# Will this change to a Trainium2 kernel pass its check?

The kernel runs 3 model parts in a row (pe, gru, lumina) on the 8 cores of one Trainium2 chip. It is written with Tile and Bass and kept as a source tree under src/, which a build step joins into one file. The check builds it, runs it in the instruction-level simulator with the race detector on, and compares the outputs with a reference. The source before the change passes.

## The change

~~~diff
--- a/src/common/banks.py
+++ b/src/common/banks.py
@@ -48,7 +48,7 @@
     ("rows1_early", (3,), "l_wo", "l_wo", ()),
     ("l_norm", (3, 4), "l_wo", "l_wo", ("rows1_early",)),
     ("down_late", (5,), "l_wo", "l_wo", ()),
-    ("shift2", (6,), "l_wo", "l_wo", ("part",)),
+    ("shift2", (6, 1), "l_wo", "l_wo", ("part",)),
     ("warm_wo2", (6,), "l_wo", "l_wo", ("part", "shift2")),
     ("rows0_late", (7,), "l_wo", "l_wo", ("sum",)),
     ("gate", (0, 2, 3, 5), "l_ff", "l_ff", ()),
--- a/src/lumina/mlp.py
+++ b/src/lumina/mlp.py
@@ -3,19 +3,29 @@
 from src.lumina import mod, reduce
 from src.common.warm import warm
 from src.lumina.config import GATE_M, HC, INPUT_PARTS, KC, OWN, PARTS, TOKENS
-BANKS_GATE, BANKS_UP, BANKS_DOWN, BANKS_SUM, BANKS_ROWS, BANK_SHIFT = (banks.of(n) for n in ("gate", "gated", "part2", "sum2", "rows2", "shift2"))
+BANKS_GATE, BANKS_UP, BANKS_DOWN, BANKS_SUM, BANKS_ROWS, BANKS_SHIFT = (banks.of(n) for n in ("gate", "gated", "part2", "sum2", "rows2", "shift2"))
 AHEAD = 3
-def shift_columns(k, free):
-    nc, sb, ps = k.nc, k.sb, k.sb.bank(BANK_SHIFT)[:, 0 : 2 * HC]
+def shift_rows(k, free):
+    nc, sb, rows = k.nc, k.sb, []
     for pair in (*free, (k.dve, k.gains)):
         k.pe.after(*pair)
-    for i, (key, w) in enumerate((("l_gate", sb.l_w_gate), ("l_up", sb.l_w_up))):
-        for i_half in range(2):
-            k.stream.wait(k.pe, f"{key}{i_half}")
-        for j in range(HC):
-            for c in range(KC):
-                out = ps[:, HC * i + j : HC * i + j + 1]
-                inst = nc.tensor.matmul(out, lhsT=w[:, c, j * P : (j + 1) * P], rhs=sb.l_sh2[:, c : c + 1], start=(c == 0), stop=(c == KC - 1))
+    for i, (key, w, line, copy) in enumerate((("l_gate", sb.l_w_gate, k.act, nc.scalar.copy), ("l_up", sb.l_w_up, k.dve, nc.vector.tensor_copy))):
+        for part in range(2):
+            k.stream.wait(k.pe, f"{key}{part}")
+        ps = sb.bank(BANKS_SHIFT[i])
+        for c in range(KC):
+            j, lhs = c % 4, sb.l_sh2[:, c : c + 1].broadcast_to([P, 32])
+            inst = nc.tensor.matmul(ps[32 * j : 32 * j + 32], lhsT=lhs, rhs=w[:, c], start=c < 4, stop=c >= KC - 4, skip_group_check=True)
+        line.after(k.pe, k.pe.mark(inst))
+        rows.append((line, line.mark(copy(sb.l_srow[:, i], ps))))
+    return rows
+def shift_columns(k, rows):
+    nc, sb, ps = k.nc, k.sb, k.sb.bank(BANKS_SHIFT[0])[:, 0 : 2 * HC]
+    for pair in rows:
+        k.pe.after(*pair)
+    for n in range(2 * HC):
+        lhs = sb.l_srow[:, n // HC, n % HC * P : (n % HC + 1) * P]
+        inst = nc.tensor.matmul(ps[:, n : n + 1], lhsT=lhs, rhs=sb.k_32th[:, :], start=True, stop=True)
     k.dve.after(k.pe, k.pe.mark(inst))
     return k.dve.mark(nc.vector.tensor_copy(sb.l_bgu[:, :], ps))
 def hidden(k, shifted, past):
--- a/src/lumina/plan.py
+++ b/src/lumina/plan.py
@@ -62,6 +62,7 @@
     ("l_sh2", 1312, (P, 12), BF, "start", "end"),
     ("l_bgu", 1280, (P, 8), F32, "start", "end"),
     ("l_h2", V0 + 23296, (P, 12, 32), BF, "l_wo", "l_wo"),
+    ("l_srow", V0 + 24064, (P, 2, 512), BF, "l_wo", "l_wo"),
     ("l_hid", V0 + 24064, (P, 4, 256), BF, "l_ff", "l_down"),
     ("l_sg", V0 + 26112, (P, 2, 256), F32, "l_ff", "l_ff"),
     ("l_yt", V0 + 26112, (P, 12, 32), F32, "l_down", "end"),
--- a/src/schedule.py
+++ b/src/schedule.py
@@ -54,13 +54,14 @@
             early.keep()
             sixth.some(8)
             mark = early.rows()
-            shifted.append(mlp_of_lumina.shift_columns(k, free))
+            shifted.extend(mlp_of_lumina.shift_rows(k, free))
             k.pe.after(*mark)
             early_rows.append(mark)
         def send_rows(part, rows, *ready):
             k.x.to_first([y2[part].pieces(k, (0, rows, *ready))])
             y2[part].sent(k)
         x2 = lumina.middle(k, x, send_early, sixth.some)
+        shifts = mlp_of_lumina.shift_columns(k, shifted)
         mlp.output_chunk(k, y, 6, sixth.ps, sixth.mark)
         wide, narrow = mlp.late_rows(k, y, banks.of("rows0_late"))
         last_rows = (0, sb.pe_y0n[:, 0, 768:1024], (k.act, wide)), (8, sb.pe_y0n[0:32, 1, 768:1024], (k.act, narrow))
@@ -71,7 +72,7 @@
         tables.use(k, tables.SILU)
         y0.arrived(k, k.sp)
         k.x.arrived(k.sp, "h2b")
-        mlp_of_lumina.run(k, x2, shifted[0], (k.act, narrow), send_rows)
+        mlp_of_lumina.run(k, x2, shifts, (k.act, narrow), send_rows)
         k.x.departed(k.pool, k.x.so_far())
     y0.store(k, k.outs[0], slice(0, 768), (k.nc.sync,) * 2)
     with passage(k, "wide", (), (y1, y0_last)):
~~~

## Review

The diff moves the shift product of lumina/mlp.py into two stages called from schedule.py, with a row stage inside send_early and a column stage after lumina.middle. This look asks in which order the schedule issues the two stages and what runs between them.

~~~text
$ cat -n src/schedule.py | sed -n '1,80p'
1	from concourse import mybir
2	from src.common import banks, tables
3	from src.common.names import P
4	from src.common.results import Rows
5	from src.common.sections import passage
6	from src.common.warm import warm
7	from src.gru import layer as gru
8	from src.gru.output import rows as rows_of
9	from src.lumina import enter, fold, project
10	from src.lumina import layer as lumina
11	from src.lumina import mlp as mlp_of_lumina
12	from src.lumina.config import PARTS
13	from src.pe import layer as pe
14	from src.pe import mlp
15	def run(k):
16	    with k.tc.manual_schedule(engines={mybir.EngineType.SP}):
17	        stages(k)
18	def stages(k):
19	    sb = k.sb
20	    y0, y0_last, y1 = Rows(k, "y0", 10, 768), Rows(k, "y0_last", 10, 256), Rows(k, "y1", 6, 768)
21	    y2 = [Rows(k, f"y2{i}", 2, P * (chunks.stop - chunks.start)) for i, chunks in enumerate(PARTS)]
22	    with passage(k, "all", [row[0] for row in sb.rows], (y0,), (y1, y0_last, *y2)):
23	        y, entry, angles = pe.run(k)
24	        angles.spread(k)
25	        ones, folded, y0_rows = enter.blank(k), fold.Fold(k), mlp.RowsOf(k, y, banks.of("rows0"))
26	        weights = lumina.Late(k)
27	        g, late = gru.run(k, entry, weights.beside, folded, angles.make)
28	        x, free = enter.norm_and_send(k, g, late, lambda: y0_rows.turn(range(3)))
29	        weights.behind()
30	        folded.scale()
31	        folded.weights()
32	        last = rows_of(k, sb.l_xT[:, 0:6], (k.dve, x), banks.of("rows1_late"), sb.g_y1[:, 1], k.act)
33	        y0_rows.turn(range(3, 6))
34	        wide, narrow = y0_rows.copy(slice(0, 768))
35	        for line, mark in free:
36	            k.pe.after(line, mark)
37	        project.seed(k, folded, (0,))
38	        seventh = mlp.LateChunk(k, 7, banks.of("down_last"), [(k.act, last)])
39	        seventh.some(20)
40	        k.pe.after(k.act, narrow)
41	        project.seed(k, folded, (1,))
42	        blanked = enter.blank_rows(k)
43	        k.x.arrived(k.pool, "nall")
44	        wide_rows, narrow_rows = (0, sb.pe_y0n[:, 0, 0:768], (k.act, wide)), (8, sb.pe_y0n[0:32, 1, 0:768], (k.act, narrow))
45	        k.x.to_first([y0.pieces(k, wide_rows, narrow_rows), y1.pieces(k, (4, sb.g_y1[0:32, 1], (k.act, last)))])
46	        turns, v = project.run(k, folded, angles.mark, ones, seventh.some)
47	        early, shifted, early_rows = gru.Early(k, g), [], []
48	        k.pe.after(k.pool, blanked)
49	        mixed = lumina.weigh_heads(k, turns, v, early, lambda: mlp.output_chunk(k, y, 7, seventh.ps, seventh.mark))
50	        sixth = mlp.LateChunk(k, 6, banks.of("down_late"), [mixed[2]])
51	        def send_early():
52	            free = (k.act, k.act.n), (k.dve, k.dve.n)
53	            early.make()
54	            early.keep()
55	            sixth.some(8)
56	            mark = early.rows()
57	            shifted.append(mlp_of_lumina.shift_columns(k, free))
58	            k.pe.after(*mark)
59	            early_rows.append(mark)
60	        def send_rows(part, rows, *ready):
61	            k.x.to_first([y2[part].pieces(k, (0, rows, *ready))])
62	            y2[part].sent(k)
63	        x2 = lumina.middle(k, x, send_early, sixth.some)
64	        mlp.output_chunk(k, y, 6, sixth.ps, sixth.mark)
65	        wide, narrow = mlp.late_rows(k, y, banks.of("rows0_late"))
66	        last_rows = (0, sb.pe_y0n[:, 0, 768:1024], (k.act, wide)), (8, sb.pe_y0n[0:32, 1, 768:1024], (k.act, narrow))
67	        k.x.to_first([y0_last.pieces(k, *last_rows), y1.pieces(k, (0, sb.g_y1[0:64, 0], *early_rows))])
68	        for out in (y1, y0_last):
69	            out.sent(k)
70	        warm(k, banks.of("warm_wo2"), 10)
71	        tables.use(k, tables.SILU)
72	        y0.arrived(k, k.sp)
73	        k.x.arrived(k.sp, "h2b")
74	        mlp_of_lumina.run(k, x2, shifted[0], (k.act, narrow), send_rows)
75	        k.x.departed(k.pool, k.x.so_far())
76	    y0.store(k, k.outs[0], slice(0, 768), (k.nc.sync,) * 2)
77	    with passage(k, "wide", (), (y1, y0_last)):
78	        for out in (y1, y0_last):
79	            out.arrived(k, k.sp)
80	    y1.store(k, k.outs[1])
~~~

Lines 51 to 63 show the old shift product inside send_early, whose callback lumina.middle receives; the new columns would follow line 63, ahead of output_chunk 6 at line 64. This look asks how src/lumina/mlp.py shapes the weights, uses the marks and writes l_bgu.

~~~text
$ cat -n src/lumina/mlp.py | sed -n '1,80p'
1	from src.common import banks
2	from src.common.names import ACT, ALU, P
3	from src.lumina import mod, reduce
4	from src.common.warm import warm
5	from src.lumina.config import GATE_M, HC, INPUT_PARTS, KC, OWN, PARTS, TOKENS
6	BANKS_GATE, BANKS_UP, BANKS_DOWN, BANKS_SUM, BANKS_ROWS, BANK_SHIFT = (banks.of(n) for n in ("gate", "gated", "part2", "sum2", "rows2", "shift2"))
7	AHEAD = 3
8	def shift_columns(k, free):
9	    nc, sb, ps = k.nc, k.sb, k.sb.bank(BANK_SHIFT)[:, 0 : 2 * HC]
10	    for pair in (*free, (k.dve, k.gains)):
11	        k.pe.after(*pair)
12	    for i, (key, w) in enumerate((("l_gate", sb.l_w_gate), ("l_up", sb.l_w_up))):
13	        for i_half in range(2):
14	            k.stream.wait(k.pe, f"{key}{i_half}")
15	        for j in range(HC):
16	            for c in range(KC):
17	                out = ps[:, HC * i + j : HC * i + j + 1]
18	                inst = nc.tensor.matmul(out, lhsT=w[:, c, j * P : (j + 1) * P], rhs=sb.l_sh2[:, c : c + 1], start=(c == 0), stop=(c == KC - 1))
19	    k.dve.after(k.pe, k.pe.mark(inst))
20	    return k.dve.mark(nc.vector.tensor_copy(sb.l_bgu[:, :], ps))
21	def hidden(k, shifted, past):
22	    nc, sb = k.nc, k.sb
23	    hid, half = {}, INPUT_PARTS[0].stop
24	    root = sb.l_rsall[:, :, :].rearrange("p r t -> p (r t)")
25	    k.act.after(k.dve, shifted)
26	    k.dve.after(k.dve, shifted)
27	    def products(w, ps, j, chunks):
28	        for c in chunks:
29	            inst = nc.tensor.matmul(ps, lhsT=w[:, c, j * P : (j + 1) * P], rhs=sb.l_h2all[:, :, c], start=(c == 0), stop=(c == KC - 1), skip_group_check=True)
30	        return inst
31	    pairs = [(j, *(sb.bank(banks_of[j])[:, 0:TOKENS] for banks_of in (BANKS_GATE, BANKS_UP))) for j in range(HC)]
32	    k.x.arrived(k.pe, "h2a")
33	    for j, gate, up in pairs:
34	        products(sb.l_w_gate, gate, j, range(half))
35	        if j == HC // 2:
36	            k.pe.after(*past)
37	        products(sb.l_w_up, up, j, range(half))
38	    k.x.arrived(k.pe, "h2b")
39	    k.x.arrived(k.dve, "root")
40	    for j, gate, up in pairs:
41	        sg, u = sb.l_sg[:, j % 2], sb.l_u[:, j % 2]
42	        k.dve.after(k.pe, k.pe.mark(products(sb.l_w_gate, gate, j, range(half, KC))))
43	        k.dve.after(k.dve, hid.get(j - 2))
44	        k.act.after(k.dve, k.dve.mark(nc.vector.tensor_mul(sg, gate, root)))
45	        silu = k.act.mark(nc.scalar.activation(out=sg, in_=sg, func=ACT.Silu, bias=sb.l_bgu[:, j : j + 1], scale=1.0))
46	        k.dve.after(k.pe, k.pe.mark(products(sb.l_w_up, up, j, range(half, KC))))
47	        k.dve.chain(nc.vector.tensor_mul(u, up, root))
48	        k.dve.after(k.act, silu)
49	        bias = sb.l_bgu[:, HC + j : HC + j + 1]
50	        hid[j] = k.dve.mark(nc.vector.scalar_tensor_tensor(out=sb.l_hid[:, j], in0=u, scalar=bias, in1=sg, op0=ALU.add, op1=ALU.mult))
51	    return hid
52	def run(k, x2_mark, shifted, past, follow):
53	    nc, sb = k.nc, k.sb
54	    hid = hidden(k, shifted, past)
55	    k.send_free = k.x.so_far()
56	    k.stream.wait(k.pe, "l_down")
57	    spreads = []
58	    def product(m, j):
59	        k.pe.after(k.dve, hid[j])
60	        w, out = sb.l_w_down[:, j, m * P : (m + 1) * P], sb.bank(BANKS_DOWN[m % 4])[:, 0:TOKENS]
61	        return nc.tensor.matmul(out, lhsT=w, rhs=sb.l_hid[:, j], start=(j == 0), stop=(j == HC - 1))
62	    for m in range(AHEAD):
63	        for j in range(HC - 1):
64	            product(m, j)
65	    for m in range(KC):
66	        ps = sb.bank(BANKS_DOWN[m % 4])[:, 0:TOKENS]
67	        if m >= 4:
68	            k.pe.after(*spreads[m - 4])
69	        for j in range(HC - 1 if m < AHEAD else 0, HC):
70	            inst = product(m, j)
71	        spreads.append(reduce.spread(k, m, ps, k.pe.mark(inst)))
72	        reduce.send(k, "ff", spreads, "h2b")
73	    k.dve.after(k.dve, x2_mark)
74	    for spread in spreads[8:]:
75	        k.pe.after(*spread)
76	    warm(k, BANKS_ROWS[0], 6)
77	    sums = [part_sums(k, half, chunks) for half, chunks in enumerate(PARTS)]
78	    for half, chunks in enumerate(PARTS):
79	        follow(half, sb.l_yn[:, P * chunks.start : P * chunks.stop], *output(k, half, sums[half]))
80	def part_sums(k, half, chunks):
~~~

The schedule hunk places the row stage in the callback of lumina.middle and the column stage after middle, while the banks hunk gives shift2 bank 1 in addition. This look asks which names hold banks 6 and 1 in section l_wo and what each tuple field says about overlap.

~~~text
$ cat -n src/common/banks.py | sed -n '1,80p'
1	from src.common.stages import STAGES
2	ROWS = (
3	    ("tile", (0, 1), "start", "qkv", ()),
4	    ("q", (2,), "start", "qkv", ()),
5	    ("k", (3,), "start", "qkv", ()),
6	    ("pair", (4, 5), "start", "qkv", ()),
7	    ("v", (6,), "start", "qkv", ()),
8	    ("spare", (7,), "start", "qkv", ()),
9	    ("max", (0, 1, 2), "att", "att", ()),
10	    ("max_first", (1, 2, 3, 4), "att", "att", ("max",)),
11	    ("score", (3, 4, 5), "att", "att", ("max_first",)),
12	    ("out", (6, 7), "att", "att", ()),
13	    ("own", (1, 2), "att", "att", ("max", "max_first")),
14	    ("wo0", (0,), "att", "att", ("max",)),
15	    ("norm0", (1, 2), "att", "att", ("max", "max_first", "own")),
16	    ("wo1", (0,), "wo", "wo", ()),
17	    ("norm1", (1, 2), "wo", "wo", ()),
18	    ("up0", (3, 4, 0, 1), "wo", "up", ("wo1", "norm1")),
19	    ("wo2", (5,), "wo", "wo", ()),
20	    ("norm2", (6, 7), "wo", "wo", ()),
21	    ("up", (2, 5, 6, 7), "up", "up", ()),
22	    ("down", (0, 1, 2, 3), "down", "down", ()),
23	    ("rows0", (4, 7), "gru_out", "gru_out", ()),
24	    ("gate_rx", (0, 1), "gru", "gru", ()),
25	    ("gate_z", (2, 3), "gru", "gru", ()),
26	    ("gate_h", (4,), "gru", "gru", ()),
27	    ("state", (5, 6), "down", "gru", ()),
28	    ("warm_gru", (7,), "gru", "gru", ()),
29	    ("shift", (7, 3), "gru", "gru", ("gate_z", "warm_gru")),
30	    ("angles", (1,), "gru", "gru", ("gate_rx",)),
31	    ("late", (1, 3), "gru", "gru_out", ("gate_rx", "gate_z", "shift", "angles")),
32	    ("norm_x", (0, 2), "gru_out", "l_in", ()),
33	    ("rows1_late", (5,), "gru_out", "l_in", ()),
34	    ("down_last", (5,), "l_in", "l_qkv", ("rows1_late",)),
35	    ("warm_in", (3,), "l_in", "l_in", ()),
36	    ("pack", (0, 1, 2), "l_qkv", "l_qkv", ()),
37	    ("mean", (3, 4), "l_qkv", "l_qkv", ()),
38	    ("l_v", (6, 7), "l_qkv", "l_qkv", ()),
39	    ("l_score", (0, 1, 2), "l_att", "l_att", ()),
40	    ("l_max", (3, 4, 6), "l_att", "l_att", ()),
41	    ("l_out", (3, 4, 5), "l_att", "l_att", ("l_max",)),
42	    ("l_turn", (3, 4), "l_att", "l_att", ("l_max", "l_out")),
43	    ("l_row", (7, 2), "l_att", "l_att", ("l_score",)),
44	    ("warm_att", (7,), "l_att", "l_att", ("l_row",)),
45	    ("early", (7,), "l_att", "l_att", ("l_row", "warm_att")),
46	    ("part", (0, 1, 2, 6), "l_wo", "l_wo", ()),
47	    ("sum", (7, 0), "l_wo", "l_wo", ("part",)),
48	    ("rows1_early", (3,), "l_wo", "l_wo", ()),
49	    ("l_norm", (3, 4), "l_wo", "l_wo", ("rows1_early",)),
50	    ("down_late", (5,), "l_wo", "l_wo", ()),
51	    ("shift2", (6,), "l_wo", "l_wo", ("part",)),
52	    ("warm_wo2", (6,), "l_wo", "l_wo", ("part", "shift2")),
53	    ("rows0_late", (7,), "l_wo", "l_wo", ("sum",)),
54	    ("gate", (0, 2, 3, 5), "l_ff", "l_ff", ()),
55	    ("gated", (1, 6, 4, 7), "l_ff", "l_ff", ()),
56	    ("part2", (0, 1, 2, 6), "l_down", "l_down", ()),
57	    ("sum2", (3, 4, 2, 6), "l_down", "l_down", ("part2",)),
58	    ("rows2", (5, 7, 0, 1), "l_down", "l_down", ("part2",)),
59	)
60	def checked(rows):
61	    stage, table = STAGES.index, {}
62	    for i, (name, banks, first, last, _) in enumerate(rows):
63	        for other, others, a, b, _ in rows[:i]:
64	            meet = stage(first) <= stage(b) and stage(a) <= stage(last) and set(banks) & set(others)
65	            assert not meet or other in rows[i][4], (other, name)
66	        table[name] = banks
67	    return table
68	TABLE = checked(ROWS)
69	def of(name):
70	    banks = TABLE[name]
71	    return banks[0] if len(banks) == 1 else banks
~~~

The plan hunk places l_srow at V0 + 24064 in phase l_wo with shape (P, 2, 512) in BF. This look asks which other tiles of the lumina plan cover those bytes in that phase and how V0 is defined.

~~~text
$ cat -n src/lumina/plan.py | sed -n '1,80p'
1	from src.common.names import BF, F32, P
2	from src.pe.plan import A0, W_DN
3	W0 = 68608
4	V0 = 4096
5	L0, L1 = A0, A0 + 29184 + 18048
6	ROWS = (
7	    ("l_w_qkv", W0, (P, 12, 576), BF, "down", "l_qkv"),
8	    ("l_w_o", W0 + 13824, (P, 2, 1536), BF, "down", "l_wo"),
9	    ("l_w_mod", W_DN, (P, 12, 1152), BF, "start", "qkv"),
10	    ("l_w_gate", W0 + 47616, (P, 12, 512), BF, "gru", "l_ff"),
11	    ("l_w_up", W0 + 59904, (P, 12, 512), BF, "gru", "l_ff"),
12	    ("l_w_down", W0 + 72192, (P, 4, 1536), BF, "gru", "l_down"),
13	    ("l_silu", 3264, (P, 12), BF, "start", "wo"),
14	    ("l_modown", 3296, (P, 9), F32, "start", "gru"),
15	    ("l_mod", 3360, (P, 8, 9), F32, "start", "end"),
16	    ("l_g1", 3648, (P, 12), F32, "start", "end"),
17	    ("l_g2", 3712, (P, 12), F32, "start", "end"),
18	    ("l_th", 3776, (P, 12), F32, "start", "gru"),
19	    ("l_c0", 3872, (P, 12), F32, "start", "gru"),
20	    ("l_nT", L0 + 25856, (P, 6, 32), BF, "l_in", "l_in"),
21	    ("l_cx", L0 + 26240, (P, 6, 32), F32, "l_in", "l_in"),
22	    ("l_sqx", L0 + 27008, (P, 6, 32), BF, "l_in", "l_in"),
23	    ("l_rx", L0 + 27392, (P, 2, 32), F32, "l_in", "l_in"),
24	    ("l_nall", L0 + 7680, (P, 8, 6, 32), BF, "up", "l_qkv"),
25	    ("l_sh", 3936, (P, 12), BF, "start", "end"),
26	    ("l_brow", W0 + 22272, (P, 576), BF, "gru", "l_qkv"),
27	    ("l_f0", L0 + 5120, (P, 576), F32, "gru", "l_in"),
28	    ("l_f1", L0 + 10752, (P, 576), F32, "gru", "l_in"),
29	    ("l_f2", L0 + 13056, (P, 576), F32, "gru", "l_in"),
30	    ("l_f3", L0 + 15360, (P, 576), F32, "gru", "l_in"),
31	    ("l_f4", L0 + 52480, (P, 576), F32, "gru", "l_in"),
32	    ("l_f5", W0 + 19968, (P, 576), F32, "gru", "l_in"),
33	    ("l_xT", L1, (P, 12, 32), BF, "l_in", "l_wo"),
34	    ("l_angx", W0 + 84480, (P, 8, 2, 32, 2), BF, "gru", "l_in"),
35	    ("l_angn", L0 + 7424, (P, 2, 2, 32), BF, "up", "l_in"),
36	    ("l_cosT", W0 + 86784, (P, 256), BF, "gru", "l_qkv"),
37	    ("l_sinT", W0 + 87296, (P, 256), BF, "gru", "l_qkv"),
38	    ("l_recv", V0, (P, 8, 384), BF, "l_in", "l_down"),
39	    ("l_h2all", V0 + 6144, (P, 8, 12, 32), BF, "l_in", "l_ff"),
40	    ("l_sq", V0 + 18432, (P, 3, 256), BF, "l_qkv", "l_qkv"),
41	    ("l_rs", V0 + 19968, (P, 3, 256), F32, "l_qkv", "l_qkv"),
42	    ("l_ln", V0 + 23040, (P, 3, 256), F32, "l_qkv", "l_qkv"),
43	    ("l_qg", V0 + 26112, (P, 3, 256), BF, "l_qkv", "l_qkv"),
44	    ("l_t1", V0 + 27648, (P, 3, 256), BF, "l_qkv", "l_qkv"),
45	    ("l_t2", V0 + 29184, (P, 3, 256), BF, "l_qkv", "l_qkv"),
46	    ("l_qa", W_DN + 19456, (P, 3, 256), BF, "gru", "l_att"),
47	    ("l_ka", W_DN + 20992, (P, 3, 256), BF, "gru", "l_att"),
48	    ("l_va", W_DN + 22528, (P, 2, 3, 66), BF, "gru", "l_att"),
49	    ("l_PT", V0 + 35328, (P, 3, 2, 256), BF, "l_att", "l_att"),
50	    ("l_mixt", V0 + 38400, (P, 2, 192), BF, "l_att", "l_att"),
51	    ("l_rec", V0 + 40448, (P, 3, 2), F32, "l_att", "l_att"),
52	    ("l_m2", V0 + 42496, (P, 6), BF, "l_att", "l_att"),
53	    ("l_mix", V0 + 42528, (P, 2, 256), BF, "l_in", "l_wo"),
54	    ("l_send", V0 + 43552, (P, 8, 12, 32), BF, "l_wo", "l_down"),
55	    ("l_x2", V0 + 18432, (P, 12, 32), F32, "l_wo", "l_down"),
56	    ("l_x2b", V0 + 19968, (P, 12, 32), BF, "l_wo", "l_wo"),
57	    ("l_c", V0 + 20736, (P, 12, 32), F32, "l_wo", "l_wo"),
58	    ("l_sq2", V0 + 22272, (P, 12, 32), BF, "l_wo", "l_wo"),
59	    ("l_rstd", V0 + 23040, (P, 2, 32), F32, "l_wo", "l_wo"),
60	    ("l_rsall", V0 + 33536, (P, 8, 32), F32, "l_in", "l_ff"),
61	    ("l_u", V0 + 19968, (P, 2, 256), F32, "l_ff", "l_ff"),
62	    ("l_sh2", 1312, (P, 12), BF, "start", "end"),
63	    ("l_bgu", 1280, (P, 8), F32, "start", "end"),
64	    ("l_h2", V0 + 23296, (P, 12, 32), BF, "l_wo", "l_wo"),
65	    ("l_hid", V0 + 24064, (P, 4, 256), BF, "l_ff", "l_down"),
66	    ("l_sg", V0 + 26112, (P, 2, 256), F32, "l_ff", "l_ff"),
67	    ("l_yt", V0 + 26112, (P, 12, 32), F32, "l_down", "end"),
68	    ("l_y", V0 + 29696, (P, 12, 32), BF, "l_down", "end"),
69	    ("l_yn", V0 + 30464, (32, 1536), BF, "l_down", "end"),
70	)
~~~

The bank list has warm_wo2 on bank 6 after shift2. With the copy into l_bgu now moved past lumina.middle, this look asks where the banks and the helpers named around line 70 of src/schedule.py are defined.

~~~text
$ grep -rnE 'def (middle|warm|output_chunk|late_rows|after|mark|chain|wait|some|sent|spread|bank|departed|arrived|keep|to_first|weigh_heads|rows)\b|k_32th|"part"|"sum"|V0 \+|"l_norm"|send_early' src
src/pe/first.py:50:    def spread(self, i, *parts):
src/pe/norm.py:16:def rows(k, s, t):
src/pe/layer.py:63:    def keep(n, bank, mark):
src/pe/mlp.py:51:def output_chunk(k, y, m, ps, mark):
src/pe/mlp.py:80:    def some(self, count=HC):
src/pe/mlp.py:107:def late_rows(k, y, bank):
src/pe/attention.py:95:def keep(k, s, j):
src/gru/output.py:36:def rows(k, x, mark, bank, out, line):
src/gru/layer.py:43:    def keep(self):
src/gru/layer.py:47:    def rows(self):
src/gru/state.py:45:def keep(k, g, s):
src/schedule.py:51:        def send_early():
src/schedule.py:63:        x2 = lumina.middle(k, x, send_early, sixth.some)
src/common/warm.py:1:def warm(k, bank, count):
src/common/arena.py:31:    def bank(self, first, count=1):
src/common/banks.py:46:    ("part", (0, 1, 2, 6), "l_wo", "l_wo", ()),
src/common/banks.py:47:    ("sum", (7, 0), "l_wo", "l_wo", ("part",)),
src/common/banks.py:49:    ("l_norm", (3, 4), "l_wo", "l_wo", ("rows1_early",)),
src/common/banks.py:51:    ("shift2", (6,), "l_wo", "l_wo", ("part",)),
src/common/banks.py:52:    ("warm_wo2", (6,), "l_wo", "l_wo", ("part", "shift2")),
src/common/banks.py:53:    ("rows0_late", (7,), "l_wo", "l_wo", ("sum",)),
src/common/lines.py:7:    def mark(self, inst):
src/common/lines.py:11:    def chain(self, inst):
src/common/lines.py:15:    def after(self, line, value):
src/common/stream.py:25:    def wait(self, line, key):
src/common/stream.py:29:    def arrived(self, line, i):
src/common/results.py:17:    def sent(self, k):
src/common/results.py:19:    def arrived(self, k, line):
src/common/consts.py:9:    ("k_32th", 3968, (P, 1), BF, "start", "end"),
src/common/consts.py:27:    nc.gpsimd.memset(sb.k_32th[:, :], 1 / 32)
src/common/rope.py:5:    def spread(self, k, jobs, parts=range(4)):
src/common/exchange.py:25:    def to_first(self, sends):
src/common/exchange.py:39:    def arrived(self, line, key):
src/common/exchange.py:51:    def departed(self, line, counts):
src/lumina/reduce.py:6:def spread(k, m, ps, mark):
src/lumina/output.py:6:BANKS, BANKS_SUM, BANKS_NORM, BANK_SPARE = (banks.of(n) for n in ("part", "sum", "l_norm", "warm_wo2"))
src/lumina/layer.py:18:    def spread(self, k):
src/lumina/layer.py:22:def weigh_heads(k, turns, v, early, spare):
src/lumina/layer.py:26:def middle(k, x, idle, fill):
src/lumina/plan.py:39:    ("l_h2all", V0 + 6144, (P, 8, 12, 32), BF, "l_in", "l_ff"),
(68 lines in all)
~~~

That grep showed k_32th as a (P, 1) tile filled with 1/32, and src/lumina/output.py holding banks part, sum, l_norm and warm_wo2 as BANK_SPARE. This look asks who writes and reads those banks inside the layer's middle, and what the callback follows there.

~~~text
$ cat -n src/lumina/output.py | sed -n '1,70p'
1	from src.common import banks, consts, norm
2	from src.common.names import P
3	from src.common.warm import warm
4	from src.lumina import mod, reduce
5	from src.lumina.config import EPS, GATE_A, INPUT_PARTS, KC, OWN, PARTS, TOKENS, WIDTH
6	BANKS, BANKS_SUM, BANKS_NORM, BANK_SPARE = (banks.of(n) for n in ("part", "sum", "l_norm", "warm_wo2"))
7	def partials(k, mixed):
8	    nc, sb = k.nc, k.sb
9	    spreads, banks_of = [], lambda m: sb.bank(BANKS[m % 4])[:, 0:TOKENS]
10	    for i in range(2):
11	        k.stream.wait(k.pe, f"l_w_o{i}")
12	    def product(m, chunk):
13	        if m >= 4 and chunk == 0:
14	            k.pe.after(*spreads[m - 4])
15	        for h in ((0, 1), (2,))[chunk]:
16	            k.pe.after(*mixed[h])
17	        w = sb.l_w_o[:, chunk, m * P : (m + 1) * P]
18	        return nc.tensor.matmul(banks_of(m), lhsT=w, rhs=sb.l_mix[:, chunk], start=chunk == 0, stop=chunk == 1)
19	    for m in range(4):
20	        product(m, 0)
21	    for m in range(KC):
22	        if m >= 4:
23	            product(m, 0)
24	        mark = k.pe.mark(product(m, 1))
25	        spreads.append(reduce.spread(k, m, banks_of(m), mark))
26	        reduce.send(k, "att", spreads, "nall")
27	def finish(k, x_mark, idle, fill):
28	    nc, sb = k.nc, k.sb
29	    idle()
30	    parts = []
31	    k.dve.after(k.dve, x_mark)
32	    for part, chunks in enumerate(PARTS):
33	        x2 = sb.l_x2[:, chunks]
34	        reduce.gated(k, "att", part, BANKS_SUM[part], GATE_A, x2)
35	        rounded = k.dve.mark(nc.vector.tensor_add(sb.l_x2b[:, chunks], x2, sb.l_xT[:, chunks]))
36	        x2_mark = k.dve.mark(nc.vector.tensor_add(x2, x2, sb.l_xT[:, chunks]))
37	        parts += [(sb.l_x2b[:, m], k.dve, rounded) for m in range(chunks.start, chunks.stop)]
38	    total = norm.sums(k, parts, BANKS_NORM[0], OWN)
39	    def gather(part, mark):
40	        chunks = INPUT_PARTS[part]
41	        k.pool.after(k.dve, mark)
42	        k.x.gather(f"h2{'ab'[part]}", sb.l_h2all[:, :, chunks].rearrange("p r c t -> p r (c t)"), sb.l_h2[:, chunks].rearrange("p c t -> p (c t)"), (k.pool, "att1"))
43	    steps = norm.split_norm(
44	        k, x2_mark, sb.l_x2[:, :, :], total, sb.l_c[:, :, :], sb.l_sq2[:, :, :], sb.l_rstd[:, 1], sb.l_rstd[:, 0], KC, OWN, WIDTH,
45	        consts.eps(k, EPS), BANKS_NORM, sb.l_h2[:, :, :], sb.l_g2[:, :], INPUT_PARTS, gather,
46	    )
47	    next(steps)
48	    warm(k, BANK_SPARE, 3)
49	    k.pool.after(k.act, norm.finish(steps))
50	    k.x.gather("root", sb.l_rsall[:, :, :], sb.l_rstd[:, 0])
51	    fill()
52	    return x2_mark
~~~

The schedule passes send_early and sixth.some to middle at src/lumina/layer.py line 26. This look asks how src/pe/mlp.py orders output_chunk, the late chunk and late_rows.

~~~text
$ cat -n src/pe/mlp.py | sed -n '48,125p'
48	    k.pool.after(k.dve, mark)
49	    bias = k.sb.v_bdls[:, :].unsqueeze(2).broadcast_to([P, KC, cols.stop - cols.start])
50	    k.x2_moved = k.pool.mark(k.nc.gpsimd.tensor_add(k.sb.pe_x2[:, :, cols], k.sb.pe_x2e[:, :, cols], bias))
51	def output_chunk(k, y, m, ps, mark):
52	    k.dve.after(k.pe, mark)
53	    y[m] = k.dve.mark(
54	        k.nc.vector.scalar_tensor_tensor(
55	            out=k.sb.pe_y0[:, m], in0=ps, scalar=vectors.col(k, "pe_ls_m", m), in1=k.sb.pe_x2[:, m], op0=ALU.mult, op1=ALU.add
56	        )
57	    )
58	def down(k, act, follow):
59	    nc, sb = k.nc, k.sb
60	    y = {}
61	    k.dve.after(k.pool, k.x2_moved)
62	    for m in range(NOW):
63	        ps = sb.bank(BANKS_DOWN[m % 4])[:, 0:OWN]
64	        k.pe.after(k.act, act[HC // 2])
65	        k.pe.after(k.dve, y.get(m - 4))
66	        for j in range(HC):
67	            if m == 0:
68	                k.pe.after(k.act, act[j])
69	                if j % 4 == 0:
70	                    k.stream.wait(k.pe, f"w_dn{j // 4}")
71	            inst = nc.tensor.matmul(ps, lhsT=sb.w_dn[:, j, m * P : (m + 1) * P], rhs=sb.pe_hid[:, j], start=(j == 0), stop=(j == HC - 1))
72	        output_chunk(k, y, m, ps, k.pe.mark(inst))
73	        follow(m, y[m])
74	    k.down_done = k.pe.n
75	    return y
76	class LateChunk:
77	    def __init__(self, k, m, bank, free=()):
78	        self.k, self.free, self.next = k, free, 0
79	        self.ps, self.cols = k.sb.bank(bank)[:, 0:OWN], slice((m - NOW) * P, (m - NOW + 1) * P)
80	    def some(self, count=HC):
81	        k = self.k
82	        if not self.next:
83	            k.stream.wait(k.pe, "w_dn_last")
84	            for pair in self.free:
85	                k.pe.after(*pair)
86	        for j in range(self.next, min(self.next + count, HC)):
87	            inst = k.nc.tensor.matmul(self.ps, lhsT=k.sb.w_dn_last[:, j, self.cols], rhs=k.sb.pe_hid[:, j], start=(j == 0), stop=(j == HC - 1), skip_group_check=True)
88	        self.next += count
89	        if self.next >= HC:
90	            self.mark = k.pe.mark(inst)
91	class RowsOf:
92	    def __init__(self, k, y, banks):
93	        self.k, self.y = k, y
94	        self.a, self.b = k.sb.bank_bf(banks[0]), k.sb.bank_bf(banks[1])[0:32]
95	    def turn(self, chunks):
96	        k, sb = self.k, self.k.sb
97	        for m in chunks:
98	            k.pe.after(k.dve, self.y[m])
99	            k.nc.tensor.transpose(self.a[:, m * P : (m + 1) * P], sb.pe_y0[:, m, 0:P], sb.k_ident[:, :])
100	            inst = k.nc.tensor.transpose(self.b[:, m * P : (m + 1) * P], sb.pe_y0[:, m, P:OWN], sb.k_ident[:, :])
101	        self.turned = k.pe.mark(inst)
102	    def copy(self, cols):
103	        k, sb = self.k, self.k.sb
104	        k.act.after(k.pe, self.turned)
105	        wide = k.act.mark(k.nc.scalar.copy(sb.pe_y0n[:, 0, cols], self.a[:, cols]))
106	        return wide, k.act.mark(k.nc.scalar.copy(sb.pe_y0n[0:32, 1, cols], self.b[:, cols]))
107	def late_rows(k, y, bank):
108	    nc, sb, n = k.nc, k.sb, (KC - NOW) * P
109	    a, b, cols = sb.bank_bf(bank)[:, 0:n], sb.bank_bf(bank)[0:32, n : 2 * n], slice(NOW * P, KC * P)
110	    for m in range(NOW, KC):
111	        k.pe.after(k.dve, y[m])
112	        at = slice((m - NOW) * P, (m - NOW + 1) * P)
113	        nc.tensor.transpose(a[:, at], sb.pe_y0[:, m, 0:P], sb.k_ident[:, :])
114	        inst = nc.tensor.transpose(b[:, at], sb.pe_y0[:, m, P:OWN], sb.k_ident[:, :])
115	    k.act.after(k.pe, k.pe.mark(inst))
116	    wide = k.act.mark(nc.scalar.copy(sb.pe_y0n[:, 0, cols], a))
117	    return wide, k.act.mark(nc.scalar.copy(sb.pe_y0n[0:32, 1, cols], b))
~~~

output.py shows three warm products into bank 6 at line 48, after idle() and after norm.sums and next(steps); the gate row copy on ACT reads bank 6 before them. mlp.py shows late_rows waiting on y[m] from DVE. This look asks what PE waits on inside the norm before line 48.

~~~text
$ cat -n src/common/norm.py | sed -n '1,75p'
1	from src.common.names import ACT, ALU, P
2	def sums(k, parts, bank, n):
3	    for i, part in enumerate(parts):
4	        mark = sum_part(k, part, bank, n, i == 0, i == len(parts) - 1)
5	    return mark
6	def sum_part(k, part, bank, n, first, last):
7	    rows, line, mark = part
8	    k.pe.after(line, mark)
9	    inst = k.nc.tensor.matmul(k.sb.bank(bank)[:, 0:n], lhsT=k.sb.k_ones[:, :], rhs=rows, start=first, stop=last)
10	    return k.pe.mark(inst) if last else 0
11	def root(k, bank, n, mark, width, eps, ln, rstd):
12	    nc = k.nc
13	    k.act.after(k.pe, mark)
14	    m = k.act.mark(nc.scalar.activation(out=ln, in_=k.sb.bank(bank)[:, 0:n], func=ACT.Ln, scale=1.0 / width, bias=eps))
15	    k.act.after(k.act, m)
16	    m = k.act.mark(nc.scalar.activation(out=rstd, in_=ln, func=ACT.Exp, scale=-0.5))
17	    return m
18	def finish(steps):
19	    while True:
20	        try:
21	            next(steps)
22	        except StopIteration as end:
23	            return end.value
24	class Stepwise:
25	    def __init__(self, k, line, x, xb, c, sq, rs, width, eps, banks):
26	        self.k, self.line, self.x, self.xb, self.c, self.sq, self.rs = k, line, x, xb, c, sq, rs
27	        self.width, self.eps, self.banks, self.chunks, self.n = width, eps, banks, x.shape[1], x.shape[2]
28	    def row(self, ap):
29	        return ap.unsqueeze(1).broadcast_to([P, self.chunks, self.n])
30	    def wide(self, column):
31	        return column.unsqueeze(2).broadcast_to([P, self.chunks, self.n])
32	    def sums(self, x_mark, ready, gain):
33	        k, nc = self.k, self.k.nc
34	        total = sums(k, [(self.xb[:, i], *ready) for i in range(self.chunks)], self.banks[0], self.n)
35	        k.dve.after(k.pe, total)
36	        k.dve.after(k.dve, x_mark)
37	        mean = self.row(k.sb.bank(self.banks[0])[:, 0 : self.n])
38	        self.centred = k.dve.mark(nc.vector.scalar_tensor_tensor(out=self.c, in0=mean, scalar=-1.0 / self.width, in1=self.x, op0=ALU.mult, op1=ALU.add))
39	        self.line.after(k.dve, self.centred)
40	        inst = nc.vector.tensor_mul(self.sq, self.c, self.c) if self.line is k.dve else nc.scalar.activation(out=self.sq, in_=self.c, func=ACT.Square)
41	        self.squared = self.line.mark(inst)
42	        k.pool.after(self.line, self.squared)
43	        self.gained = k.pool.chain(nc.gpsimd.tensor_mul(self.c, self.c, self.wide(gain)))
44	    def root(self):
45	        total = sums(self.k, [(self.sq[:, i], self.line, self.squared) for i in range(self.chunks)], self.banks[1], self.n)
46	        self.rooted = root(self.k, self.banks[1], self.n, total, self.width, self.eps, self.rs[:, 1], self.rs[:, 0])
47	    def finish(self, out, bias):
48	        k, nc = self.k, self.k.nc
49	        k.dve.after(k.pool, self.gained)
50	        k.dve.after(k.act, self.rooted)
51	        k.dve.chain(nc.vector.tensor_mul(self.c, self.c, self.row(self.rs[:, 0])))
52	        return k.dve.mark(nc.vector.tensor_add(out, self.c, self.wide(bias)))
53	def split_norm(k, x_mark, x, total, c, sq, ln, rstd, chunks, n, width, eps, banks, out, gain, parts, follow):
54	    nc = k.nc
55	    k.dve.after(k.pe, total)
56	    k.dve.after(k.dve, x_mark)
57	    mean = k.sb.bank(banks[0])[:, 0:n].unsqueeze(1).broadcast_to([P, chunks, n])
58	    centred = k.dve.chain(nc.vector.scalar_tensor_tensor(out=c, in0=mean, scalar=-1.0 / width, in1=x, op0=ALU.mult, op1=ALU.add))
59	    k.act.after(k.dve, centred)
60	    squared = k.act.mark(nc.scalar.activation(out=sq, in_=c, func=ACT.Square))
61	    for i, part in enumerate(parts):
62	        wide = gain[:, part].unsqueeze(2).broadcast_to([P, part.stop - part.start, n])
63	        follow(i, k.dve.mark(nc.vector.tensor_mul(out[:, part], c[:, part], wide)))
64	    yield
65	    return root(k, banks[1], n, sums(k, [(sq[:, i], k.act, squared) for i in range(chunks)], banks[1], n), width, eps, ln, rstd)
~~~

The order of the bank 6 copy against the warm products depends on what the helpers emit. This look asks what src/common/warm.py does with the bank.

~~~text
$ grep -rnE '^.*(def |self\.|nc\.|assert|warm|wait|bank|return|for ).*$' src/common/warm.py
1:def warm(k, bank, count):
3:    for _ in range(count):
4:        k.nc.tensor.matmul(k.sb.bank(bank), lhsT=k.sb.k_ident[:, :], rhs=rhs, start=True, stop=True)
~~~

The marks of the row copies are handed on through k.pe.after in shift_columns. This look asks how src/common/lines.py counts marks, and when after() adds a wait.

~~~text
$ cat -n src/common/lines.py | sed -n '1,40p'
1	class Line:
2	    def __init__(self, tc, engine, name):
3	        self.e, self.name = engine, name
4	        self.sem = tc.alloc_semaphore(f"line_{name}")
5	        self.n = 0
6	        self.seen = {}
7	    def mark(self, inst):
8	        inst.then_inc(self.sem, 1)
9	        self.n += 1
10	        return self.n
11	    def chain(self, inst):
12	        value = self.mark(inst)
13	        self.after(self, value)
14	        return value
15	    def after(self, line, value):
16	        if value and self.seen.get(line.name, 0) < value:
17	            self.e.wait_ge(line.sem, value)
18	            self.seen[line.name] = value
19	class Batch:
20	    def __init__(self, tc, name):
21	        self.name, self.sem, self.n = name, tc.alloc_semaphore(f"batch_{name}"), 0
22	    def load(self, engine, out, in_):
23	        engine.dma_start(out=out, in_=in_).then_inc(self.sem, 16)
24	        self.n += 16
25	        return self
26	    def done(self, line):
27	        if line.seen.get(self.name, 0) < self.n:
28	            line.e.wait_ge(self.sem, self.n)
29	            line.seen[self.name] = self.n
~~~

norm.py lines 53 to 64 put no PE wait on ACT before the warm products of output.py line 48, and lines.py shows that after() adds a wait only for a value above the one already seen. This look asks whether reduce.gated makes PE or DVE wait on ACT, and who reads the part banks in spread.

~~~text
$ cat -n src/lumina/reduce.py | sed -n '1,60p'
1	from src.common.names import P
2	from src.lumina import mod
3	from src.lumina.config import OWN, PARTS
4	def count(part):
5	    return PARTS[part].stop - PARTS[part].start
6	def spread(k, m, ps, mark):
7	    dst, src = k.sb.l_send[:, :, m], ps.rearrange("p (s t) -> p s t", t=OWN)
8	    line, copy = ((k.act, k.nc.scalar.copy), (k.dve, k.nc.vector.tensor_copy))[m % 2]
9	    line.after(k.pe, mark)
10	    k.x.departed(line, k.send_free)
11	    return line, line.mark(copy(dst, src))
12	def send(k, key, spreads, behind):
13	    for i, chunks in enumerate(PARTS):
14	        if len(spreads) == chunks.stop:
15	            for line, mark in spreads[-2:]:
16	                k.pool.after(line, mark)
17	            dst = k.sb.l_recv[:, :, :].rearrange("p r (m t) -> p r m t", t=OWN)[:, :, chunks].rearrange("p r m t -> p r (m t)")
18	            k.x.scatter(f"{key}{i}", dst, k.sb.l_send[:, :, chunks].rearrange("p s m t -> p s (m t)"), (k.pool, behind))
19	def total(k, key, part, bank):
20	    k.x.arrived(k.pe, f"{key}{part}")
21	    return sums(k, PARTS[part], bank)
22	def sums(k, chunks, bank):
23	    cols, n = slice(chunks.start * OWN, chunks.stop * OWN), (chunks.stop - chunks.start) * OWN
24	    ps = k.sb.bank(bank)[:, 0:n]
25	    for r in range(8):
26	        inst = k.nc.tensor.matmul(ps, lhsT=k.sb.k_ident[:, :], rhs=k.sb.l_recv[:, r, cols], start=(r == 0), stop=(r == 7))
27	    return ps.rearrange("p (m t) -> p m t", t=OWN), k.pe.mark(inst)
28	def gated(k, key, part, bank, which, out):
29	    sums, mark = total(k, key, part, bank)
30	    gate = mod.vector(k, which, PARTS[part].start, count(part)).unsqueeze(2).broadcast_to([P, count(part), OWN])
31	    k.dve.after(k.pe, mark)
32	    return k.dve.chain(k.nc.vector.tensor_mul(out, sums, gate))
~~~

reduce.py lines 19 to 32 put no PE or DVE wait on ACT, and spread alternates ACT and DVE on the part banks. Line 2 of src/common/warm.py was not printed by the earlier grep. This look asks whether that line waits on ACT.

~~~text
$ cat -n src/common/warm.py | sed -n '1,4p'
1	def warm(k, bank, count):
2	    rhs = k.sb.k_mats[:, :, :].rearrange("p a b -> p (a b)")
3	    for _ in range(count):
4	        k.nc.tensor.matmul(k.sb.bank(bank), lhsT=k.sb.k_ident[:, :], rhs=rhs, start=True, stop=True)
~~~

warm.py lines 2 to 4 hold no wait and write into the bank passed in. The gate row copy on ACT is thus left unordered with the three warm products on bank 6. The check is to show whether the detector reports this pair. Still open: the body of early.rows, the exchange code, other plans at the bytes of l_srow, the start flags of the four row groups and the precision.

## Verdict

1. The change computes the shift rows in banks 6 (gate) and 1 (up), copies them to l_srow on ACT and DVE, and names those copies to k.pe.after in shift_columns, after lumina.middle (schedule.py 63).
2. Bank 6 is also BANK_SPARE: output.py 48 issues three warm products there, after idle() at line 29. warm.py 2-4 has no wait. Before, the reader of bank 6 was the DVE copy to l_bgu, and the PE waits on later DVE marks (rounded, output.py 35-38, norm.py 8) covered it.
3. Now the gate rows are read by ACT. Between that copy and the warm products, PE waits, among others, on the early.rows mark, taken before the copy (schedule.py 56-58), on exchange arrivals and on DVE marks. reduce.py 19-32 and norm.py 53-64 make neither PE nor DVE wait on ACT; the PE wait on squared is at line 65, after the yield. That wait, on a later ACT mark, is the first to cover the ACT copy, and it comes after the warm products. This should fire: a write against an unordered read, and likely also overwritten rows.
4. Bank 1: its last spread, that of chunk 9, runs on DVE (reduce.py 8); free covers it. The DVE copy of bank 1 precedes rounded.
5. Warm products at schedule.py 70: late_rows waits for y[6] on DVE, issued after the l_bgu copy. This point is closed.
6. l_srow ends at 24064 + 2048 = 26112 and l_h2 ends at 23296 + 768 = 24064, so the lumina plan is closed; other plans, start flags and precision stay open, weighed lower.

Forecast: data race.

## The check

~~~text
tile_stack_pe_gru_lumina.py: 47 modules, 2438 lines
E   concourse.bass_interp.WorkerRaceCondition: Worker process crashed during simulation: 1 (exit code 1), 4 (exit code 1), 5 (exit code 1), 6 (exit code 1), 7 (exit code 1), 8 (exit code 1)
E   Worker 1 raised bass_rust.PsumBankConflict: PSUM bank conflict (core 0): PE WRITE(psum_banks) and the earlier Activation READ(psum_banks) both use PSUM bank 6, partitions 0-31, and nothing orders them: the earlier instruction is Activation instruction #242 and engine PE is only synchronized with Activation instructions through #241. Two engines may not access one 2048-byte PSUM bank within the same 32-partition quadrant at the same time, reads included and whether or not their bytes overlap (here partitions 0-127 on Activation and 0-127 on PE): the bank is one single-ported RAM per partition and the hardware does not arbitrate. On trn2 the NEFF runs to completion and NRT reports TRAINIUM_NC_ERROR_TYPE_PSUM_COLLISION (NRT_EXEC_COMPLETED_WITH_ERR, code 1004), a colliding read can return corrupted data and a colliding Activation or DVE write is mostly dropped; measured for every pairing of a PE write, an Activation read or write and a DVE read or write in one block, clean across quadrants and across banks. Order the two with a semaphore wait, or put them on different banks. (neuron-
E   Prior Instruction I-5387 : ACT TensorCopy wait:S[line_pe]>=332 out=[dt.bfloat16@timed_kernel/l_srow_233_set:[[1024, 128], [1, 512]]] in=[dt.float32@psum_banks_set+3072:[[4096, 128], [1, 512]]]  update:S[line_act]++1 layer=timed_kernel
E   Current Instruction I-5470 :  PE Matmult out=[dt.float32@psum_banks_set+3072:[[4096, 128], [1, 512]]] in=[dt.bfloat16@timed_kernel/k_mats_94_set:[[512, 128], [1, 512]], dt.bfloat16@timed_kernel/k_mats_94_set:[[512, 128], [1, 128]]] start_tensor_calc=True stop_tensor_calc=True tile_size=(128, 128) tile_position=(0, 0)  layer=timed_kernel
E   Prior READ AP: PhysicalAccessPattern(ap=[[4096, 128], [1, 512]], offset=3072, dtype=dt.float32, dynamic_ap_info=None, memref='psum_banks', memsetref='psum_banks_set', shape_register=None, bass_ap=None)
E   Current WRITE AP: PhysicalAccessPattern(ap=[[4096, 128], [1, 512]], offset=3072, dtype=dt.float32, dynamic_ap_info=None, memref='psum_banks', memsetref='psum_banks_set', shape_register=None, bass_ap=None)
E   Prior Instruction Traceback:
E     File "test_sim_stack_pe_gru_lumina.py", line 1161, in test_tile_stack_pe_gru_lumina
E       _rtest()
E     File "test_sim_stack_pe_gru_lumina.py", line 867, in test_tile_stack_pe_gru_lumina
E       _ret = tile_stack_pe_gru_lumina_kernel(tc, ins, outs)
E     File "src/main.py:35, in tile_stack_pe_gru_lumina_kernel
E       schedule__run(k)
E     File "src/schedule.py:17, in schedule__run
E       schedule__stages(k)
E     File "src/schedule.py:63, in schedule__stages
E       x2 = lumina_layer__middle(k, x, send_early, sixth.some)
E     File "src/lumina/layer.py:27, in lumina_layer__middle
E       return lumina_output__finish(k, x, idle, fill)
E     File "src/lumina/output.py:29, in lumina_output__finish
E       idle()
E     File "src/schedule.py:57, in send_early
E       shifted.extend(lumina_mlp__shift_rows(k, free))
E     File "src/lumina/mlp.py:20, in lumina_mlp__shift_rows
E       rows.append((line, line.mark(copy(sb.l_srow[:, i], ps))))
E   Current Instruction Traceback:
E     File "test_sim_stack_pe_gru_lumina.py", line 1161, in test_tile_stack_pe_gru_lumina
E       _rtest()
E     File "test_sim_stack_pe_gru_lumina.py", line 867, in test_tile_stack_pe_gru_lumina
E       _ret = tile_stack_pe_gru_lumina_kernel(tc, ins, outs)
E     File "src/main.py:35, in tile_stack_pe_gru_lumina_kernel
E       schedule__run(k)
E     File "src/schedule.py:17, in schedule__run
E       schedule__stages(k)
E     File "src/schedule.py:63, in schedule__stages
E       x2 = lumina_layer__middle(k, x, send_early, sixth.some)
E     File "src/lumina/layer.py:27, in lumina_layer__middle
E       return lumina_output__finish(k, x, idle, fill)
E     File "src/lumina/output.py:48, in lumina_output__finish
E       common_warm__warm(k, lumina_output__BANK_SPARE, 3)
E     File "src/common/warm.py:4, in common_warm__warm
E       k.nc.tensor.matmul(k.sb.bank(bank), lhsT=k.sb.k_ident[:, :], rhs=rhs, start=True, stop=True)
E   (The other workers' errors are in this exception's `raised`, and on stderr.)
1 failed
~~~

## Finding the cause

The output names the ACT copy into l_srow at mlp.py line 20 and the warm product of output.py line 48, both on bank 6, with PE synchronized with ACT through #241 while the copy is #242. This run asks whether giving bank 6 to the up rows, which DVE reads, and bank 1 to the gate rows and the columns orders the accesses.

The change gave the reading of bank 6 to ACT (k.act for l_gate, BANKS_SHIFT[0] = 6). The first PE wait that covers that copy is the one on squared at norm.py line 65, after warm. Before warm, PE waits on the DVE mark of rounded (norm.py line 8), which covers earlier DVE work and not the ACT copy. Before the change the shift product in bank 6 was read by DVE. The order (1, 6) puts the ACT copy and the columns on bank 1 and the DVE copy of the up rows on bank 6, where that DVE wait covers it before warm.

~~~diff
--- a/src/common/banks.py
+++ b/src/common/banks.py
@@ -48,7 +48,7 @@
     ("rows1_early", (3,), "l_wo", "l_wo", ()),
     ("l_norm", (3, 4), "l_wo", "l_wo", ("rows1_early",)),
     ("down_late", (5,), "l_wo", "l_wo", ()),
-    ("shift2", (6, 1), "l_wo", "l_wo", ("part",)),
+    ("shift2", (1, 6), "l_wo", "l_wo", ("part",)),
     ("warm_wo2", (6,), "l_wo", "l_wo", ("part", "shift2")),
     ("rows0_late", (7,), "l_wo", "l_wo", ("sum",)),
     ("gate", (0, 2, 3, 5), "l_ff", "l_ff", ()),
~~~

The kernel likely passes: the DVE copy of bank 6 precedes rounded, on which PE waits before the warm products, and bank 1 is written again by the columns after both row copies are waited for. What weighs against it is a fault behind the race, such as the start flags or the rounding of l_srow.

~~~text
tile_stack_pe_gru_lumina.py: 47 modules, 2438 lines
Relative error of output 0 in the simulator: 2.944e-03
Relative error of output 1 in the simulator: 4.072e-03
Relative error of output 2 in the simulator: 4.550e-03
1 passed
~~~

## Why

In the changed src/lumina/mlp.py, shift_rows puts the gate rows in PSUM bank 6 and copies them into l_srow on ACT. Later in lumina.middle, warm at src/lumina/output.py line 48 writes bank 6. Before it, PE waits on the DVE mark rounded, which does not cover the ACT copy; the wait on squared (src/common/norm.py line 65), a later ACT mark, comes after warm. The failing run names this pair: the copy is ACT instruction #242, and PE is synchronized with ACT through #241. With shift2 as (1, 6), ACT reads bank 1 and DVE reads bank 6, and the run passed.

In these runs, the warm products at line 48 held where the last shift copy out of bank 6 before them was on DVE, ahead of rounded, and failed where it was on ACT.

Read before the verdict: src/schedule.py:1-80, src/lumina/mlp.py:1-80, src/common/banks.py:1-80, src/lumina/plan.py:1-80, src/lumina/output.py:1-70, src/pe/mlp.py:48-125, src/common/norm.py:1-75, src/common/lines.py:1-40, src/lumina/reduce.py:1-60, src/common/warm.py:1-4.
